# Will this change to a Trainium2 kernel pass its check?

The kernel runs 3 model parts in a row (internlm, longf, tinymoe) on the 8 cores of one Trainium2 chip. It is written with Tile and Bass and kept as a source tree under src/, which a build step joins into one file. The check builds it, runs it in the instruction-level simulator with the race detector on, and compares the outputs with a reference. The source before the change passes.

## The change

~~~diff
--- a/src/common/program.py
+++ b/src/common/program.py
@@ -11,6 +11,7 @@
         self.marks = Marks(tc)
         self.stream = Stream(tc, self.marks)
         self.flips = Banks(self.arena, [0, 1])
+        self.spread = Banks(self.arena, [2, 3, 4, 5])
         self.pairs = Banks(self.arena, [2, 3])
         self.wide = Banks(self.arena, [2, 3, 4, 5], width=2)
         self.turns = Banks(self.arena, [5, 4])
--- a/src/internlm/attention.py
+++ b/src/internlm/attention.py
@@ -30,12 +30,12 @@
     count = i + 1
     turned = plan.weightsT.take()
     for g, engine in enumerate(engines):
-        bank = k.turns.take("turn", [P, count, P], BF16)
+        bank = (k.flips if count == TILES else k.turns).take("turn", [P, count, P], BF16)
         flip(k.nc, bank, [plan.weighted[i][g][:, j, :] for j in range(count)], k.consts.ident)
         copy(k.nc, engine, turned[:, :count, g, :], bank[:])
     plan.weighted[i] = turned
 def mix_values(k, plan, i):
-    out = k.mixes.take("mix", [HEAD, QUERIES, P], F32)
+    out = (k.sums if i == TILES - 1 else k.mixes).take("mix", [HEAD, QUERIES, P], F32)
     chain(k.nc, out[:], [(plan.v[:, j, :], plan.weighted[i][:, j]) for j in range(i + 1)])
     plan.mixed[i] = plan.mix.take()
     copy(k.nc, "act", plan.mixed[i][:], out[:])
--- a/src/internlm/loads.py
+++ b/src/internlm/loads.py
@@ -13,7 +13,7 @@
         yield Load(tile, tile[:], k.ins[f"internlm_{name}"][rows, :].rearrange("(i p) e -> p i e", p=P))
 def first_loads(k, plan):
     x = [Load(plan.x[i], plan.x[i][:], k.ins["internlm_x"][i * P : (i + 1) * P, :]) for i in range(TILES)]
-    yield Load(plan.gain_raw, plan.gain_raw[:], k.ins["internlm_g_a"][:].rearrange("(p s) -> p s", s=STEPS), "scalar")
+    yield Load(plan.gain_row, plan.gain_row[:], k.ins["internlm_g_a"][:].unsqueeze(0), "scalar")
     yield x[0]
     yield from projection_loads(k, plan, 0, (1, 2))
     yield x[1]
--- a/src/internlm/plan.py
+++ b/src/internlm/plan.py
@@ -1,4 +1,4 @@
-from src.common.arena import A, C, D, Ring
+from src.common.arena import A, B, C, D, Ring
 from src.common.memory import GATHERED, WORK, WORK_END, X_OWN, Y_ALL
 from src.common.types import BF16, CORES, F32, P
 from src.internlm.config import (
@@ -42,14 +42,15 @@
         self.far = k.nc.dram_tensor("far", [CORES, P, PACK], BF16)
         self.first_xT = a.sbuf("first_xT", [P, STEPS, P], BF16, A + 8192, "attn1-attn2")
         self.near_part = s.ring("near_part", [P, READ], BF16, 2, "attn1-attn2")
-        self.far_part = Ring(a, "far_part", [P, CORES, BOTH], BF16, A + 28_672, 2, "proj1-attn2")
         self.junk = Ring(a, "junk", [P, WIDTH], BF16, A + 24_576, 1, "load-attn1")
+        self.xg = Ring(a, "xg", [P, WIDTH], BF16, A + 28_672, 2, "load-attn1")
+        self.gain = a.sbuf("gain", [P, WIDTH], BF16, B + 25_600, "load-attn1")
+        self.gain_row = a.sbuf("gain_row", [1, WIDTH], BF16, B + 29_696, "load")
+        self.far_part = Ring(a, "far_part", [P, CORES, BOTH], BF16, B + 25_600, 2, "proj1-attn2")
         s = k.area(WORK, WORK_END)
         self.angles = [
             [s.take(name, [P, len(part), HEAD // 2], BF16, "load-attn1") for name in ("cos", "sin")] for part in ANGLE_PARTS
         ]
-        self.gain_raw = s.take("gain_raw", [P, STEPS], BF16, "load")
-        self.gain = s.take("gain", [P, STEPS], F32, "load-attn1")
         self.root = s.take("root", [P, TILES], F32, "load-attn1")
         self.mean_square = s.take("mean_square", [P, TILES], F32, "load-attn1")
         self.raw = s.ring("raw", [P, TURNED, HEAD], BF16, 1, "attn1")
@@ -61,7 +62,7 @@
         self.weightsT = s.ring("weightsT", [P, TILES, QUERIES, P], BF16, 1, "attn1")
         self.small = s.ring("small", [P, 4, QUERIES], F32, 4, "attn1")
         self.mix = k.area(X_OWN, Y_ALL).ring("mix", [P, QUERIES, P], BF16, TILES, "attn1-attn2")
-        self.flipped, self.projected, self.raws, self.heads = {}, {}, {}, {}
+        self.scaled, self.flipped, self.projected, self.raws, self.heads = {}, {}, {}, {}, {}
         self.scores, self.scored, self.weighted, self.mixed = {}, {}, {}, {}
     def angles_of(self, i):
         part = next(n for n, tiles in enumerate(ANGLE_PARTS) if i in tiles)
--- a/src/internlm/tokens.py
+++ b/src/internlm/tokens.py
@@ -2,18 +2,18 @@
 from src.common.evac import copy
 from src.common.norms import inverse_root, mean_square
 from src.common.pe import flip
-from src.common.types import BF16, P
-from src.internlm.config import CHUNKS, EPS, FAR_COLUMNS, NEAR_COLUMNS, READ, STEPS, WIDTH, spot
+from src.common.types import ALU, BF16, F32, P
+from src.internlm.config import EPS, FAR_COLUMNS, NEAR_COLUMNS, READ, STEPS, WIDTH, spot
 HALF = STEPS // 2
-def widen_gain(k, plan):
-    k.nc.vector.tensor_copy(plan.gain[:], plan.gain_raw[:])
-def scale_weights(k, plan, chunk, weights):
-    size = STEPS // CHUNKS
-    for n in range(size):
-        gain = plan.gain[:, chunk * size + n : chunk * size + n + 1]
-        for w in weights:
-            rows = plan.w[chunk][w][:, n, :]
-            k.nc.vector.tensor_scalar_mul(rows, rows, gain)
+def spread_gain(k, plan):
+    size = WIDTH // 4
+    for n in range(4):
+        columns, bank = slice(n * size, (n + 1) * size), k.spread.take("gain", [P, size], F32)
+        k.nc.tensor.matmul(bank[:], lhsT=k.consts.row(0, 1, P), rhs=plan.gain_row[:, columns], start=True, stop=True)
+        copy(k.nc, ("dve", "act")[n % 2], plan.gain[:, columns], bank[:])
+def scale_tokens(k, plan, i):
+    plan.scaled[i] = plan.xg.take()
+    k.nc.vector.tensor_tensor(plan.scaled[i][:], plan.x[i][:], plan.gain[:], ALU.mult)
 def statistics(k, plan, i, core):
     one = slice(i, i + 1)
     mean_square(k.nc, plan.mean_square[:, one], plan.x[i][:], WIDTH, plan.junk.take()[:])
@@ -24,7 +24,7 @@
         k.nc.gpsimd.tensor_copy(mine[:, FAR_COLUMNS:], plan.x[i][:, bass.ds(core * NEAR_COLUMNS, NEAR_COLUMNS)])
 def flip_tokens(k, plan, i):
     xT = plan.flipped[i] = plan.xT.take() if i else plan.first_xT
-    blocks = plan.x[i][:].rearrange("t (p s) -> t s p", s=STEPS)
+    blocks = plan.scaled[i][:].rearrange("t (p s) -> t s p", s=STEPS)
     for half, engine in enumerate(("dve", "act")):
         bank = k.flips.take("flip", [P, HALF, P], BF16)
         flip(k.nc, bank, [blocks[:, half * HALF + s, :] for s in range(HALF)], k.consts.ident)
--- a/src/schedule.py
+++ b/src/schedule.py
@@ -60,8 +60,8 @@
             "load_w_o": lambda: self.load(loads1.output_loads(k, p, self.core)),
             "stats": lambda i: tokens1.statistics(k, p, i, self.pool_core),
             "flip": lambda i: tokens1.flip_tokens(k, p, i),
-            "widen_gains": lambda: tokens1.widen_gain(k, p),
-            "scale": lambda c, *weights: tokens1.scale_weights(k, p, c, weights),
+            "spread_gain": lambda: tokens1.spread_gain(k, p),
+            "scale": lambda i: tokens1.scale_tokens(k, p, i),
             "kv": kv,
             "q": q,
             "raise_heads": lambda i: qkv1.scale_heads(k, p, i),
--- a/src/score.py
+++ b/src/score.py
@@ -7,7 +7,7 @@
     return lambda *numbers, after=None: Step(name, numbers, after)
 stats = step("stats")
 flip = step("flip")
-widen_gains = step("widen_gains")
+spread_gain = step("spread_gain")
 score = step("score")
 scale = step("scale")
 load_w_o = step("load_w_o")
@@ -72,33 +72,35 @@
 load_lift = step("load_lift")
 load_lower = step("load_lower")
 INTERNLM = (
-    wake(36), widen_gains(), flip(0), stats(0), scale(0, 1, 2), load_w_o(), load_biases(), load_rows(), load_lift(0, 0),
-    kv(0, 0), flip(1), stats(1), scale(1, 1, 2), kv(0, 1), raise_key(), turn_key(), load_heads(),
-    kv(1, 0), kv(1, 1), flip_key(), flip(2), stats(2), scale(0, 0), q(1, 0), scale(1, 0), q(1, 1), raise_heads(1), turn(1), kv(2, 0),
+    spread_gain(), wake(20), scale(0), flip(0), stats(0), load_w_o(), load_biases(), load_rows(), load_lift(1, 0),
+    kv(0, 0), scale(1), flip(1), stats(1), kv(0, 1), raise_key(), turn_key(), scale(2), load_heads(),
+    kv(1, 0), kv(1, 1), flip_key(), flip(2), stats(2), q(1, 0), q(1, 1), scale(3), raise_heads(1), turn(1), kv(2, 0),
     flip(3), stats(3), kv(2, 1), flip_heads(1), q(2, 0), score(1), begin_weights(1), q(2, 1), raise_heads(2), end_weights(1), turn(2),
-    kv(3, 0), late_consts(), near_consts(), kv(3, 1), flip_weights(1), q(3, 0), flip_heads(2), mix(1), q(3, 1), raise_heads(3),
-    score(2), begin_weights(2), turn(3), near_part(1, "act", "act"), q(0, 0), flip_heads(3), end_weights(2), score(3),
-    flip_weights(2, "act", "act"), begin_weights(3), mix(2), q(0, 1), end_weights(3), flip_weights(3), near_part(2), mix(3), wake(5),
-    near_part(3), raise_query(), turn_query(),
+    kv(3, 0), late_consts(), kv(3, 1), flip_weights(1), scale(4), q(3, 0), flip_heads(2), mix(1), q(3, 1), raise_heads(3),
+    score(2), begin_weights(2), turn(3), near_part(1, "act", "act"), flip(4), flip_heads(3), end_weights(2), score(3), near_consts(),
+    flip_weights(2, "act", "act"), begin_weights(3), kv(4, 0), mix(2), kv(4, 1), end_weights(3), flip_weights(3), near_part(2), mix(3), q(4, 0),
+    near_part(3), q(4, 1), raise_heads(4), turn(4),
 )
 CROSSING = (
-    near_sum(1), flip(4), near_sum(2), near_sum(3), mark_sent(1), load_lift(0, 1, after=1), load_lower(0),
-    stats(4), flip2(0), project2(0), flip2(1), flip_heads2(0), project2(1), flip_heads2(1), flip2(2), project2(2), flip_heads2(2),
+    near_sum(1), wake(8), near_sum(2), wake(8), near_sum(3), mark_sent(1), load_lift(1, 1, after=1), load_lift(0, 1),
+    flip_heads(4), score(4), flip2(0), begin_weights(4), project2(0), flip2(1), flip_heads2(0), project2(1), stats(4), flip_heads2(1), flip2(2),
+    project2(2), flip_heads2(2),
 )
 LONGF = (
-    near_attend(0), near_attend(1), near(0), kv(4, 0), near_attend(2), near_attend(3), mark_sent(2), load_lift(1, after=2), load_small(),
-    kv(4, 1), q(4, 0), q(4, 1), flip_rows(), flip_query(), raise_heads(4), score(0), begin_weights(0),
-    near(1), turn(4), end_weights(0), near(2), far_part(1, "act"), near(3), near(4), near(5), near(6),
-    flip_weights(0), flip_heads(4), mix(0), score(4), begin_weights(4),
-    near(7), mark_sent(3), load_lift(2, 1, after=3), load_lift(2, 0), end_weights(4), flip_weights(4), wake(8), mix(4), widen_gain(),
+    near_attend(0), near_attend(1), end_weights(4), near(0), flip_weights(4), near_attend(2), mix(4), near_attend(3), mark_sent(2),
+    load_lift(0, 0, after=2), load_lower(0), load_small(),
+    near_part(4), q(0, 0), q(0, 1), flip_rows(), raise_query(), turn_query(), weigh2(0),
+    near(1), flip_query(), near(2), far_part(1, "act"), near(3), near(4), wake(4), near(5), near(6), near_sum(4),
+    weigh2(1), score(0), wake(8),
+    near(7), mark_sent(3), load_lift(2, 1, after=3), load_lift(2, 0), begin_weights(0), far_part(2), end_weights(0), flip2(3), project2(3),
+    flip_weights(0), flip_heads2(3), mix(0), far_part(3), widen_gain(),
 )
 TINYMOE = (
-    flip3(), near_part(4), lift(0, 0), scales(), lift(0, 1), far_part(2), factors(), lift(0, 2), lift(0, 3),
-    load_lift(3), near_sum(4), gate(0), weigh2(0), lift(1, 0), flip_weights2(0), far_part(3), lift(1, 1), mix2(0), weigh2(1),
-    lift(1, 2), flip_weights2(1), far_part(4), lift(1, 3), mix2(1), gate(1), flip2(3), far_part(0), load_lower(1), project2(3), lift(2, 0),
-    flip_heads2(3), lift(2, 1), load_own(), links(0), weigh2(2), weigh2(3), lift(2, 2), flip_weights2(2), lift(2, 3), flip_weights2(3),
-    mix2(2), mix2(3), own(0), load_lower(2), spread_norm(0), gate(2), spread_norm(1), lower(0), load_lift(4), load_lower(3), far_sum(1), far_sum(2), far_sum(3),
-    lower(1), far_sum(4), far_sum(0), own(1), load_lower(4), own(2), expert(3), own_lift(0), own_lift(1), own_lift(2),
+    flip3(), flip_weights2(0), mix2(0), weigh2(2), flip_weights2(1), lift(0, 0), mix2(1), lift(0, 1), far_part(4), far_part(0), load_own(), links(0),
+    flip_weights2(2), weigh2(3), mix2(2), lift(0, 2), lift(0, 3), flip_weights2(3), mix2(3), own(0), load_lower(1), load_lift(3),
+    load_lower(2), lift(1, 0), scales(), far_sum(1), lift(1, 1), lift(1, 2), factors(), gate(0), lift(1, 3), gate(1), far_sum(2),
+    spread_norm(0), spread_norm(1), lower(0), far_sum(3), lift(2, 0), lift(2, 1), own(1), lift(2, 2), lift(2, 3), own(2), mark_sent(6),
+    load_lift(4, after=6), load_lower(3), load_lower(4), far_sum(4), gate(2), lower(1), far_sum(0), expert(3), own_lift(0), own_lift(1), own_lift(2),
     own_lower(0), own_lower(1), own_lower(2), own(3), own_lower(3), own_lower(4), own_lower(5), own(4), links(1), send_far(),
     store_near(1, 2, 3, 4), expert(4), own(5), store_far(), lower(4), finish(0), own(6), own(7), finish(1), finish(2),
 )
--- a/src/tinymoe/plan.py
+++ b/src/tinymoe/plan.py
@@ -4,11 +4,11 @@
 from src.tinymoe.config import COLUMNS, EXPERTS, HIDDEN, HIDDEN_STEPS, SOURCE_WIDTH, STEPS, TOKENS, WIDTH
 MATRIX = 12_288
 PLACES = (
+    (A, "crit2-moe", A + 2 * MATRIX, "attn2-moe"),
     (B, "load-moe", B + 2 * MATRIX, "crit2-moe"),
-    (A, "crit2-moe", A + 2 * MATRIX, "crit2-moe"),
     (C + MATRIX, "ffn2-moe", C, "moe"),
+    (A, "moe2", A + 2 * MATRIX, "moe2"),
     (B, "moe2", B + 2 * MATRIX, "moe2"),
-    (A, "moe2", A + 2 * MATRIX, "moe2"),
 )
 class Plan:
     def __init__(self, k):
~~~

## Review

Nothing has been read yet beyond the diff, which moves PSUM banks, SBUF tiles and the order of the score. How does src/common/arena.py turn a start, a span and a ring into live memory?

~~~text
$ cat -n src/common/arena.py | sed -n '1,64p'
1	from math import prod
2	from src.common.types import BYTES
3	SLOT = 36_864
4	A, B, C, D = (n * SLOT for n in range(4))
5	SMALL = 4 * SLOT
6	END = 212_800
7	BANK = 2048
8	PHASES = ("load", "attn1", "proj1", "attn2", "crit2", "ffn2", "moe", "moe2", "out")
9	def size_of(shape, dtype):
10	    return -(-prod(shape[1:]) * BYTES[dtype] // 32) * 32
11	class Arena:
12	    def __init__(self, tc, stack):
13	        self.pool = stack.enter_context(tc.sbuf_pool(name="arena", bufs=1))
14	        self.banks = stack.enter_context(tc.psum_pool(name="banks", bufs=1))
15	        self.spots = []
16	        self.count = 0
17	    def fresh(self, name):
18	        self.count += 1
19	        return f"{name}_{self.count}"
20	    def claim(self, name, at, size, life):
21	        first, last = (PHASES.index(x) for x in (life.split("-") * 2)[:2])
22	        assert at % 32 == 0 and at + size <= END, (name, at, size)
23	        for other, lo, hi, since, until in self.spots:
24	            clash = at < hi and lo < at + size and first <= until and since <= last
25	            assert not clash, f"{name} and {other} share bytes"
26	        self.spots.append((name, at, at + size, first, last))
27	    def put(self, name, shape, dtype, at):
28	        label = self.fresh(name)
29	        return self.pool.tile(list(shape), dtype, name=label, tag=label, offset=at)
30	    def sbuf(self, name, shape, dtype, at, life):
31	        self.claim(name, at, size_of(shape, dtype), life)
32	        return self.put(name, shape, dtype, at)
33	    def psum(self, name, shape, dtype, bank):
34	        assert bank + -(-prod(shape[1:]) * BYTES[dtype] // BANK) <= 8, name
35	        label = self.fresh(name)
36	        return self.banks.tile(list(shape), dtype, name=label, tag=label, offset=bank * BANK)
37	class Area:
38	    def __init__(self, arena, start, end):
39	        self.arena, self.at, self.end = arena, start, end
40	    def _room(self, name, shape, dtype, count=1):
41	        at = self.at
42	        self.at += size_of(shape, dtype) * count
43	        assert self.at <= self.end, f"{name} ends at {self.at}, past {self.end}"
44	        return at
45	    def take(self, name, shape, dtype, life):
46	        return self.arena.sbuf(name, shape, dtype, self._room(name, shape, dtype), life)
47	    def ring(self, name, shape, dtype, count, life):
48	        return Ring(self.arena, name, shape, dtype, self._room(name, shape, dtype, count), count, life)
49	class Banks:
50	    def __init__(self, arena, banks, width=1):
51	        self.arena, self.places, self.turn = arena, banks[::width], 0
52	    def take(self, name, shape, dtype):
53	        bank = self.places[self.turn % len(self.places)]
54	        self.turn += 1
55	        return self.arena.psum(name, shape, dtype, bank)
56	class Ring:
57	    def __init__(self, arena, name, shape, dtype, at, count, life):
58	        self.arena, self.name, self.shape, self.dtype, self.at, self.count, self.turn = arena, name, list(shape), dtype, at, count, 0
59	        self.size = size_of(shape, dtype)
60	        arena.claim(name, at, self.size * count, life)
61	    def take(self):
62	        at = self.at + self.size * (self.turn % self.count)
63	        self.turn += 1
64	        return self.arena.put(self.name, self.shape, self.dtype, at)
~~~

arena.py line 25 asserts on overlapping bytes with overlapping phases, and line 55 makes a fresh tile on a rotating bank. schedule.py is where the steps of the score are likely bound to functions. How are steps run?

~~~text
$ cat -n src/schedule.py | sed -n '1,80p'
1	from contextlib import ExitStack
2	from src import score
3	from src.common.exchange import exchange
4	from src.common.pe import keep_warm
5	from src.common.program import Program
6	from src.common.types import ENGINE, F32, P
7	from src.internlm import attention as attention1
8	from src.internlm import loads as loads1
9	from src.internlm import output as output1
10	from src.internlm import qkv as qkv1
11	from src.internlm import tokens as tokens1
12	from src.internlm.plan import Plan as Plan1
13	from src.longf import attention as attention2
14	from src.longf import loads as loads2
15	from src.longf import near, own
16	from src.longf import params as params2
17	from src.longf import qkv as qkv2
18	from src.longf import tokens as tokens2
19	from src.longf.plan import Plan as Plan2
20	from src.tinymoe import experts as experts3
21	from src.tinymoe import loads as loads3
22	from src.tinymoe import output as output3
23	from src.tinymoe import tokens as tokens3
24	from src.tinymoe.pipeline import Pipeline
25	from src.tinymoe.plan import Plan as Plan3
26	LATER_SENDS = 8
27	class Schedule:
28	    def __init__(self, k):
29	        self.k = k
30	        self.one, self.two, self.three = Plan1(k), Plan2(k), Plan3(k)
31	        self.links = ExitStack()
32	        self.link = self.mark = None
33	        self.steps = self.internlm() | self.longf() | self.tinymoe()
34	    def connect(self, outs, sends, stream=None, spare=0):
35	        self.links.close()
36	        self.link = self.links.enter_context(exchange(self.k.tc, outs, sends, stream, spare))
37	    def play(self, steps):
38	        for step in steps:
39	            self.mark = step.after
40	            self.steps[step.name](*step.numbers)
41	    def load(self, loads):
42	        self.k.stream.load(loads, self.mark)
43	    def begin(self):
44	        self.load(loads1.first_loads(self.k, self.one))
45	        self.core, self.pool_core = self.k.nc.sync.partition_id(), self.k.nc.gpsimd.partition_id()
46	        one, two = self.one, self.two
47	        arrivals = (*one.near_parts.values(), *one.y_near.values(), *one.far_parts, two.near_mix_all, two.near_parts, two.near_out_rows)
48	        self.connect([t[:] for t in arrivals], len(arrivals), spare=LATER_SENDS)
49	    def internlm(self):
50	        k, p = self.k, self.one
51	        def kv(i, c):
52	            if c == 0:
53	                qkv1.open_bank(k, p, i)
54	            qkv1.project(k, p, i, c, (1, 2), c == 0, (i, c) == (0, 1))
55	        def q(i, c):
56	            if (i, c) == (0, 0):
57	                qkv1.open_bank(k, p, i)
58	            qkv1.project(k, p, i, c, (0,), (i, c) == (0, 0), c == 1)
59	        return {
60	            "load_w_o": lambda: self.load(loads1.output_loads(k, p, self.core)),
61	            "stats": lambda i: tokens1.statistics(k, p, i, self.pool_core),
62	            "flip": lambda i: tokens1.flip_tokens(k, p, i),
63	            "widen_gains": lambda: tokens1.widen_gain(k, p),
64	            "scale": lambda c, *weights: tokens1.scale_weights(k, p, c, weights),
65	            "kv": kv,
66	            "q": q,
67	            "raise_heads": lambda i: qkv1.scale_heads(k, p, i),
68	            "raise_key": lambda: qkv1.scale_heads(k, p, 0, qkv1.KEY),
69	            "raise_query": lambda: qkv1.scale_heads(k, p, 0, qkv1.QUERY),
70	            "turn": lambda i: qkv1.turn_heads(k, p, i),
71	            "turn_key": lambda: qkv1.turn_heads(k, p, 0, qkv1.KEY),
72	            "turn_query": lambda: qkv1.turn_heads(k, p, 0, qkv1.QUERY),
73	            "flip_key": lambda: qkv1.flip_heads(k, p, 0, qkv1.KEY),
74	            "flip_query": lambda: qkv1.flip_heads(k, p, 0, qkv1.QUERY),
75	            "flip_heads": lambda i: qkv1.flip_heads(k, p, i),
76	            "weigh": lambda i: attention1.weigh(k, p, i),
77	            "begin_weights": lambda i: attention1.begin_weights(k, p, i),
78	            "end_weights": lambda i: attention1.end_weights(k, p, i),
79	            "flip_weights": lambda i, *engines: attention1.flip_weights(k, p, i, engines or ("dve", "act")),
80	            "score": lambda i: attention1.score_heads(k, p, i),
~~~

schedule.py line 39 keeps a step's after in self.mark, line 42 hands that mark to the stream, and begin loads first_loads. Which banks do flips, turns, sums and mixes cover in src/common/program.py, and which of them may share banks?

~~~text
$ cat -n src/common/program.py | sed -n '1,28p'
1	from src.common.arena import END, SMALL, Area, Arena, Banks
2	from src.common.consts import Consts
3	from src.common.order import Marks
4	from src.common.stream import Stream
5	CONSTANTS_END = SMALL + 1376
6	class Program:
7	    def __init__(self, tc, ins, outs, stack):
8	        self.tc, self.nc, self.ins, self.outs = tc, tc.nc, ins, outs
9	        self.arena = Arena(tc, stack)
10	        self.consts = Consts(self.nc, Area(self.arena, SMALL, CONSTANTS_END))
11	        self.marks = Marks(tc)
12	        self.stream = Stream(tc, self.marks)
13	        self.flips = Banks(self.arena, [0, 1])
14	        self.pairs = Banks(self.arena, [2, 3])
15	        self.wide = Banks(self.arena, [2, 3, 4, 5], width=2)
16	        self.turns = Banks(self.arena, [5, 4])
17	        self.mixes = Banks(self.arena, [5])
18	        self.heads = Banks(self.arena, [7, 6])
19	        self.parts = Banks(self.arena, [4, 5])
20	        self.far = Banks(self.arena, [6, 7])
21	        self.near = Banks(self.arena, [2, 3])
22	        self.scores = Banks(self.arena, [4, 5, 0, 1, 0, 1, 0, 1, 0, 1])
23	        self.sums = Banks(self.arena, [6, 7])
24	        self.lifts = Banks(self.arena, [2, 3, 4, 5])
25	        self.lone = Banks(self.arena, [0])
26	        self.own = Banks(self.arena, [0, 4, 5])
27	    def area(self, start=CONSTANTS_END, end=END):
28	        return Area(self.arena, start, end)
~~~

program.py lists the bank groups by name. Hazards to check: bytes shared by far_part; banks. What does src/internlm/plan.py place in A and B?

~~~text
$ cat -n src/internlm/plan.py | sed -n '1,68p'
1	from src.common.arena import A, C, D, Ring
2	from src.common.memory import GATHERED, WORK, WORK_END, X_OWN, Y_ALL
3	from src.common.types import BF16, CORES, F32, P
4	from src.internlm.config import (
5	    ANGLE_PARTS,
6	    BOTH,
7	    CHUNKS,
8	    FAR_COLUMNS,
9	    HEAD,
10	    OWN,
11	    PACK,
12	    QUERIES,
13	    READ,
14	    ROWS,
15	    STEPS,
16	    TILES,
17	    TURNED,
18	    WEIGHTS,
19	    WIDTH,
20	)
21	class Plan:
22	    def __init__(self, k):
23	        a = k.arena
24	        tiles = range(TILES)
25	        self.x = [a.sbuf("x", [P, WIDTH], BF16, C + 4096 * i, "load-attn2" if i == TILES - 1 else "load-attn1") for i in tiles]
26	        s, self.w = k.area(C + 20_480, C + 36_864), [[None] * len(WEIGHTS) for _ in range(CHUNKS)]
27	        for w in (1, 2, 0):
28	            for c in range(CHUNKS):
29	                name, width = WEIGHTS[w]
30	                self.w[c][w] = s.take(name, [P, STEPS // CHUNKS, width], BF16, "load-attn2")
31	        self.xT = Ring(a, "xT", [P, STEPS, P], BF16, A, 2, "attn1")
32	        s = k.area(GATHERED, D + 36_864)
33	        self.near_parts = {i: s.take("near_parts", [P, READ], BF16, "load-attn2") for i in tiles if i}
34	        self.far_parts = [s.take("far_parts", [P, CORES, FAR_COLUMNS if i else BOTH], BF16, "load-crit2") for i in tiles]
35	        self.w_o = s.take("w_o", [P, QUERIES, WIDTH], BF16, "load-crit2")
36	        s = k.area(Y_ALL, Y_ALL + 20_480)
37	        self.y_near = {i: s.take("y_near", [P, READ], BF16, "load-attn2") for i in tiles if i}
38	        self.y_rows = {i: s.take("y_rows", [ROWS, READ], BF16, "attn1-ffn2") for i in tiles if i}
39	        self.x_rows = s.take("x_rows", [OWN, READ], BF16, "load-attn2")
40	        self.x_far = s.take("x_far", [P, PACK], BF16, "load-moe")
41	        self.y_far = s.take("y_far", [P, PACK], BF16, "crit2-moe")
42	        self.far = k.nc.dram_tensor("far", [CORES, P, PACK], BF16)
43	        self.first_xT = a.sbuf("first_xT", [P, STEPS, P], BF16, A + 8192, "attn1-attn2")
44	        self.near_part = s.ring("near_part", [P, READ], BF16, 2, "attn1-attn2")
45	        self.far_part = Ring(a, "far_part", [P, CORES, BOTH], BF16, A + 28_672, 2, "proj1-attn2")
46	        self.junk = Ring(a, "junk", [P, WIDTH], BF16, A + 24_576, 1, "load-attn1")
47	        s = k.area(WORK, WORK_END)
48	        self.angles = [
49	            [s.take(name, [P, len(part), HEAD // 2], BF16, "load-attn1") for name in ("cos", "sin")] for part in ANGLE_PARTS
50	        ]
51	        self.gain_raw = s.take("gain_raw", [P, STEPS], BF16, "load")
52	        self.gain = s.take("gain", [P, STEPS], F32, "load-attn1")
53	        self.root = s.take("root", [P, TILES], F32, "load-attn1")
54	        self.mean_square = s.take("mean_square", [P, TILES], F32, "load-attn1")
55	        self.raw = s.ring("raw", [P, TURNED, HEAD], BF16, 1, "attn1")
56	        self.qk = s.ring("qk", [P, TURNED, HEAD], BF16, 1, "attn1")
57	        self.part = s.ring("part", [P, 2, TURNED, HEAD], BF16, 1, "attn1")
58	        self.qkT = s.take("qkT", [P, TILES, TURNED, P], BF16, "attn1")
59	        self.v = s.take("v", [P, TILES, HEAD], BF16, "attn1")
60	        self.weights = s.ring("weights", [P, TILES, P], BF16, 2, "attn1")
61	        self.weightsT = s.ring("weightsT", [P, TILES, QUERIES, P], BF16, 1, "attn1")
62	        self.small = s.ring("small", [P, 4, QUERIES], F32, 4, "attn1")
63	        self.mix = k.area(X_OWN, Y_ALL).ring("mix", [P, QUERIES, P], BF16, TILES, "attn1-attn2")
64	        self.flipped, self.projected, self.raws, self.heads = {}, {}, {}, {}
65	        self.scores, self.scored, self.weighted, self.mixed = {}, {}, {}, {}
66	    def angles_of(self, i):
67	        part = next(n for n, tiles in enumerate(ANGLE_PARTS) if i in tiles)
68	        return [t[:, i - ANGLE_PARTS[part][0], :] for t in self.angles[part]]
~~~

plan.py puts xT in A to A+8192, first_xT at A+8192, far_part at A+28672 before the change, and junk at A+24576 with life load-attn1. Which parts of A and B does an expert occupy in src/tinymoe/plan.py?

~~~text
$ cat -n src/tinymoe/plan.py | sed -n '1,44p'
1	from src.common.arena import A, B, C, D
2	from src.common.memory import GATHERED, WORK, WORK_END
3	from src.common.types import BF16, CORES, F32, P
4	from src.tinymoe.config import COLUMNS, EXPERTS, HIDDEN, HIDDEN_STEPS, SOURCE_WIDTH, STEPS, TOKENS, WIDTH
5	MATRIX = 12_288
6	PLACES = (
7	    (B, "load-moe", B + 2 * MATRIX, "crit2-moe"),
8	    (A, "crit2-moe", A + 2 * MATRIX, "crit2-moe"),
9	    (C + MATRIX, "ffn2-moe", C, "moe"),
10	    (B, "moe2", B + 2 * MATRIX, "moe2"),
11	    (A, "moe2", A + 2 * MATRIX, "moe2"),
12	)
13	class Plan:
14	    def __init__(self, k):
15	        a = k.arena
16	        self.gate, self.up, self.down = [], [], []
17	        for lift, lift_life, lower, lower_life in PLACES:
18	            self.gate.append(a.sbuf("gate", [P, STEPS, HIDDEN], BF16, lift, lift_life))
19	            self.up.append(a.sbuf("up", [P, STEPS, HIDDEN], BF16, lift + MATRIX, lift_life))
20	            self.down.append(a.sbuf("down", [P, HIDDEN_STEPS, WIDTH], BF16, lower, lower_life))
21	        s = k.area(WORK + 2048, WORK_END - 3296)
22	        self.gated = s.ring("gated", [P, HIDDEN_STEPS, TOKENS], F32, 2, "moe-moe2")
23	        self.lifted = s.ring("lifted", [P, HIDDEN_STEPS, TOKENS], F32, 2, "moe-moe2")
24	        self.hT = s.take("hT", [P, STEPS, TOKENS], BF16, "moe-moe2")
25	        self.root = s.take("root3", [P, TOKENS], F32, "moe-moe2")
26	        self.factor = s.take("factor", [P, EXPERTS, TOKENS], F32, "moe-moe2")
27	        source = SOURCE_WIDTH // P
28	        d = k.area(D + 3520, GATHERED)
29	        self.scale = d.take("scale3", [TOKENS, 1], F32, "moe")
30	        self.high = d.take("high", [TOKENS, 1], BF16, "moe")
31	        self.low = d.take("low", [TOKENS, 1], F32, "moe")
32	        self.scales = d.take("scales", [TOKENS, 2, TOKENS], BF16, "moe")
33	        self.yT = d.take("yT", [P, source, TOKENS], BF16, "moe-moe2")
34	        self.squares = d.take("squares", [P, source, TOKENS], BF16, "moe")
35	        self.hidden = k.area(D, D + 1536).ring("hidden3", [P, HIDDEN_STEPS, TOKENS], BF16, 2, "moe-moe2")
36	        s = k.area(WORK_END - 128, WORK_END)
37	        self.gain_raw = s.take("gain3", [P, STEPS // 2, 2], BF16, "attn2-moe2")
38	        self.gain = s.take("gain3_wide", [P, STEPS // 2, 2], F32, "attn2-moe2")
39	        self.gates = s.take("gates", [TOKENS, EXPERTS], BF16, "attn2-moe2")
40	        s = k.area(GATHERED + 6144, GATHERED + 20_480)
41	        self.parts = s.take("parts3", [TOKENS, CORES, COLUMNS], BF16, "ffn2-out")
42	        self.y_all = s.take("y3_all", [TOKENS, CORES, COLUMNS], BF16, "ffn2-out")
43	        self.total = s.take("total3", [TOKENS, COLUMNS], BF16, "ffn2-out")
44	        self.part = a.sbuf("part3", [TOKENS, WIDTH], BF16, C, "moe2-out")
~~~

The expert places are in tinymoe/plan.py. Which banks do open_bank, project, scale_heads and flip_heads of src/internlm/qkv.py take?

~~~text
$ cat -n src/internlm/qkv.py | sed -n '1,44p'
1	from src.common.evac import copy, scaled
2	from src.common.pe import flip
3	from src.common.types import ALU, BF16, F32, P
4	from src.internlm.config import CHUNKS, HEAD, QKV, QUERIES, STEPS, TURNED, WEIGHTS
5	QUERY, KEY = range(QUERIES), range(QUERIES, TURNED)
6	SIZE = STEPS // CHUNKS
7	def spot(weight):
8	    at = sum(width for _, width in WEIGHTS[:weight])
9	    return slice(at, at + WEIGHTS[weight][1])
10	def open_bank(k, plan, i):
11	    plan.projected[i] = k.heads.take("qkv", [P, QKV], F32)
12	def project(k, plan, i, chunk, weights, start, stop):
13	    out, xT = plan.projected[i], plan.flipped[i]
14	    for n in range(SIZE):
15	        for w in weights:
16	            first, last = (n, w) == (0, weights[0]), (n, w) == (SIZE - 1, weights[-1])
17	            rhs = plan.w[chunk][w][:, n, :]
18	            lhsT = xT[:, chunk * SIZE + n, :]
19	            k.nc.tensor.matmul(out[:, spot(w)], lhsT=lhsT, rhs=rhs, start=start and first, stop=stop and last, skip_group_check=True)
20	def scale_heads(k, plan, i, heads=range(TURNED)):
21	    some, root, qkv = slice(heads[0], heads[-1] + 1), plan.root[:, i : i + 1], plan.projected[i]
22	    raw = plan.raws[i] = plan.raw.take()
23	    wide = qkv[:, heads[0] * HEAD : (heads[-1] + 1) * HEAD]
24	    scaled(k.nc, "act", raw[:, some].rearrange("t h e -> t (h e)"), wide, root)
25	    if heads[-1] == KEY[0]:
26	        scaled(k.nc, "act", plan.v[:, i, :], qkv[:, TURNED * HEAD :], root)
27	def turn_heads(k, plan, i, heads=range(TURNED)):
28	    nc, count, some = k.nc, len(heads), slice(heads[0], heads[-1] + 1)
29	    raw, part, qk = plan.raws[i], plan.part.take(), plan.qk.take()
30	    views = (raw[:, some], part[:, 0, some], part[:, 1, some], qk[:, some])
31	    pairs, straight, crossed, out = (t.rearrange("t h (two e) -> t h two e", two=2) for t in views)
32	    cos, sin = plan.angles_of(i)
33	    cos = cos.unsqueeze(1).unsqueeze(1).to_broadcast([P, count, 2, HEAD // 2])
34	    sin = sin.unsqueeze(1).to_broadcast([P, count, HEAD // 2])
35	    nc.vector.tensor_tensor(straight, pairs, cos, ALU.mult)
36	    for half in range(2):
37	        nc.vector.tensor_tensor(crossed[:, :, half, :], pairs[:, :, 1 - half, :], sin, ALU.mult)
38	    for half, op in enumerate((ALU.subtract, ALU.add)):
39	        nc.vector.tensor_tensor(out[:, :, half, :], straight[:, :, half, :], crossed[:, :, half, :], op)
40	    plan.heads[i] = qk
41	def flip_heads(k, plan, i, heads=range(TURNED)):
42	    bank = k.flips.take("flip", [P, len(heads), P], BF16)
43	    flip(k.nc, bank, [plan.heads[i][:, h, :] for h in heads], k.consts.ident)
44	    copy(k.nc, "dve", plan.qkT[:, i, heads[0] : heads[-1] + 1], bank[:])
~~~

qkv.py gives the projection banks. The change runs near_part(2) and near_part(3) while the qkv bank of tile 4 is open, so which banks do near_part, near_sum and far_part of src/internlm/output.py use?

~~~text
$ cat -n src/internlm/output.py | sed -n '1,63p'
1	from src.common import rows
2	from src.common.evac import copy
3	from src.common.first import on_first
4	from src.common.norms import add_parts
5	from src.common.pe import chain
6	from src.common.types import ALU, CORES, ENGINE, F32, P
7	from src.internlm.config import BANK_OWNERS, BOTH, FAR_COLUMNS, NEAR_COLUMNS, OWN, QUERIES, READ, ROWS, TILES, spot
8	HALVES = rows.columns(0, READ, READ // 2)
9	FAR, FIRST = slice(0, FAR_COLUMNS), slice(FAR_COLUMNS, BOTH)
10	def share(k, banks, plan, i, columns):
11	    bank = banks.take("share", [P, columns.stop - columns.start], F32)
12	    chain(k.nc, bank[:], [(plan.mixed[i][:, g, :], plan.w_o[:, g, columns]) for g in range(QUERIES)])
13	    return bank[:]
14	def near_part(k, link, plan, i, engines=("act", "dve")):
15	    part = plan.near_part.take()
16	    for columns, engine in zip(HALVES, engines):
17	        copy(k.nc, engine, part[:, columns], share(k, k.parts, plan, i, columns))
18	    rows.scatter(link, plan.near_parts[i][:], part[:])
19	def near_sum(k, link, plan, i):
20	    mine = k.consts.ident[:OWN, (i - 1) * ROWS : i * ROWS]
21	    for columns, engine in zip(HALVES, ("act", "dve")):
22	        bank = k.flips.take("sums", [ROWS, READ // 2], F32)
23	        pairs = [(mine, plan.x_rows[:, columns]), (k.consts.owners(), plan.near_parts[i][:, columns])]
24	        chain(k.nc, bank[:], pairs)
25	        copy(k.nc, engine, plan.y_rows[i][:, columns], bank[:])
26	    rows.gather(link, plan.y_near[i][:], plan.y_rows[i][:])
27	def by_owners(columns, width, count):
28	    for first in range(0, CORES, count):
29	        owners = slice(first, min(first + count, CORES))
30	        yield owners, slice(columns + owners.start * width, columns + owners.stop * width)
31	def far_part(k, link, plan, i, engines=("act", "dve")):
32	    part, n = plan.far_part.take(), 0
33	    part = part[:] if i == 0 else part[:, :, FAR]
34	    for width, first, count, mine in ((FAR_COLUMNS, READ, BANK_OWNERS, FAR), (NEAR_COLUMNS, 0, CORES // 2, FIRST))[: 2 if i == 0 else 1]:
35	        for owners, columns in by_owners(first, width, count):
36	            bank = share(k, k.parts if i == 1 else k.far, plan, i, columns)
37	            copy(k.nc, engines[n % len(engines)], part[:, owners, mine], bank.rearrange("t (s c) -> t s c", c=width))
38	            n += 1
39	    link.scatter(plan.far_parts[i][:], part, "R t S c -> S t R c")
40	def far_sum(k, plan, i):
41	    out = plan.y_far[:, spot(i)]
42	    add_parts(k.nc, out, plan.far_parts[i][:])
43	    k.nc.vector.tensor_tensor(out, out, plan.x_far[:, spot(i)], ALU.add)
44	def send_far(link, plan):
45	    plan.landed = link.to_first([plan.far[:, :, :]], [(lambda rank: plan.far[rank, :, :], plan.y_far[:])])
46	def store_near(k, plan, tiles):
47	    def store():
48	        for i in tiles:
49	            k.nc.sync.dma_start(out=k.outs[0][i * P : (i + 1) * P, 0:READ], in_=plan.y_near[i][:])
50	    on_first(k.tc, store)
51	def store_far(k, link, plan):
52	    out, far = k.outs[0], plan.far[1:, :, :].rearrange("r p c -> p r c")
53	    def others(rows, first, width):
54	        return rows[:, first + width : first + CORES * width].rearrange("t (r c) -> t r c", c=width)
55	    def store():
56	        queue = k.nc.sync
57	        for i in range(TILES):
58	            tile = out[i * P : (i + 1) * P, :]
59	            at = spot(i).start
60	            for first, width, at in ((READ, FAR_COLUMNS, at), (0, NEAR_COLUMNS, at + FAR_COLUMNS))[: 1 if i else 2]:
61	                queue.dma_start(out=tile[:, first : first + width], in_=plan.y_far[:, at : at + width])
62	                queue.dma_start(out=others(tile, first, width), in_=far[:, :, at : at + width])
63	    link.collect([plan.landed], store, ENGINE.SP)
~~~

output.py lines 14 to 43 use the parts, flips and far banks. load_lift(0, 0) now writes A from before q(0, 0), which reads first_xT at A+8192. How do Tile's pages say that overlapping tiles of a pool are ordered and released?

~~~text
$ grep -rnE 'offset=|overlap|releas|manual_schedule' docs
(library or docs, not printed)
~~~

The search pointed to docs/trainium-docs/programming-models/02-tile.md, whose lines 46 to 65 are a section on tiles placed by offset: there the first write of a tile is held back until the last use of the tiles that were written before it on the same bytes. Does that wait cover readers of the earlier tile that come later in program order?

~~~text
$ cat -n docs/trainium-docs/programming-models/02-tile.md | sed -n '44,100p'
(library or docs, not printed)
~~~

Lines 46 to 61 of that page answer it: the first write of a tile waits for the last use of tiles written earlier on its bytes, so load_lift(0, 0) waits for q(0, 1). A new hazard: qkv.py lines 24 and 26 read column i of root through the view that line 21 takes, and raise_heads(4) now precedes stats(4). Where does src/internlm/tokens.py write root for tile 4?

~~~text
$ cat -n src/internlm/tokens.py | sed -n '1,31p'
1	import concourse.bass as bass
2	from src.common.evac import copy
3	from src.common.norms import inverse_root, mean_square
4	from src.common.pe import flip
5	from src.common.types import BF16, P
6	from src.internlm.config import CHUNKS, EPS, FAR_COLUMNS, NEAR_COLUMNS, READ, STEPS, WIDTH, spot
7	HALF = STEPS // 2
8	def widen_gain(k, plan):
9	    k.nc.vector.tensor_copy(plan.gain[:], plan.gain_raw[:])
10	def scale_weights(k, plan, chunk, weights):
11	    size = STEPS // CHUNKS
12	    for n in range(size):
13	        gain = plan.gain[:, chunk * size + n : chunk * size + n + 1]
14	        for w in weights:
15	            rows = plan.w[chunk][w][:, n, :]
16	            k.nc.vector.tensor_scalar_mul(rows, rows, gain)
17	def statistics(k, plan, i, core):
18	    one = slice(i, i + 1)
19	    mean_square(k.nc, plan.mean_square[:, one], plan.x[i][:], WIDTH, plan.junk.take()[:])
20	    inverse_root(k.nc, plan.root[:, one], plan.mean_square[:, one], EPS, k.consts.half[:])
21	    mine = plan.x_far[:, spot(i)]
22	    k.nc.gpsimd.tensor_copy(mine[:, :FAR_COLUMNS], plan.x[i][:, bass.ds(core * FAR_COLUMNS + READ, FAR_COLUMNS)])
23	    if i == 0:
24	        k.nc.gpsimd.tensor_copy(mine[:, FAR_COLUMNS:], plan.x[i][:, bass.ds(core * NEAR_COLUMNS, NEAR_COLUMNS)])
25	def flip_tokens(k, plan, i):
26	    xT = plan.flipped[i] = plan.xT.take() if i else plan.first_xT
27	    blocks = plan.x[i][:].rearrange("t (p s) -> t s p", s=STEPS)
28	    for half, engine in enumerate(("dve", "act")):
29	        bank = k.flips.take("flip", [P, HALF, P], BF16)
30	        flip(k.nc, bank, [blocks[:, half * HALF + s, :] for s in range(HALF)], k.consts.ident)
31	        copy(k.nc, engine, xT[:, half * HALF : (half + 1) * HALF, :], bank[:])
~~~

Does any other place in src/ write or read the tile root or mean_square of internlm, so that column 4 could be written before raise_heads(4)?

~~~text
$ grep -rnE '\broot\b|mean_square|def inverse_root|statistics' src
src/tinymoe/tokens.py:32:    root = k.sums.take("root", [P, TOKENS], F32)
src/tinymoe/tokens.py:33:    chain(nc, root[:], [(k.consts.one[:TOKENS, :].to_broadcast([TOKENS, P]), scale) for scale in both])
src/tinymoe/tokens.py:34:    nc.vector.tensor_copy(plan.root[:], root[:])
src/tinymoe/experts.py:19:    nc.vector.tensor_tensor(gated[:], sums[0][:], plan.root[:].unsqueeze(1).to_broadcast(wide), ALU.mult)
src/tinymoe/plan.py:25:        self.root = s.take("root3", [P, TOKENS], F32, "moe-moe2")
src/tinymoe/pipeline.py:16:            (self.scaled, 2): [*banks, plan.root, plan.factor],
src/tinymoe/pipeline.py:28:        root, factor = (t.unsqueeze(1).to_broadcast(WIDE) for t in (plan.root[:], plan.factor[:, x, :]))
src/tinymoe/pipeline.py:30:        nc.vector.tensor_tensor(gated[:], banks[0][:], root, ALU.mult).then_inc(self.scaled, 1)
src/schedule.py:61:            "stats": lambda i: tokens1.statistics(k, p, i, self.pool_core),
src/internlm/tokens.py:3:from src.common.norms import inverse_root, mean_square
src/internlm/tokens.py:17:def statistics(k, plan, i, core):
src/internlm/tokens.py:19:    mean_square(k.nc, plan.mean_square[:, one], plan.x[i][:], WIDTH, plan.junk.take()[:])
src/internlm/tokens.py:20:    inverse_root(k.nc, plan.root[:, one], plan.mean_square[:, one], EPS, k.consts.half[:])
src/internlm/plan.py:53:        self.root = s.take("root", [P, TILES], F32, "load-attn1")
src/internlm/plan.py:54:        self.mean_square = s.take("mean_square", [P, TILES], F32, "load-attn1")
src/internlm/qkv.py:21:    some, root, qkv = slice(heads[0], heads[-1] + 1), plan.root[:, i : i + 1], plan.projected[i]
src/internlm/qkv.py:24:    scaled(k.nc, "act", raw[:, some].rearrange("t h e -> t (h e)"), wide, root)
src/internlm/qkv.py:26:        scaled(k.nc, "act", plan.v[:, i, :], qkv[:, TURNED * HEAD :], root)
src/common/norms.py:2:def mean_square(nc, out, row, width, junk):
src/common/norms.py:4:def inverse_root(nc, out, value, eps, half):
src/common/norms.py:12:    safe, root, shift = (scratch[:, n : n + 1] for n in range(3))
src/common/norms.py:14:    nc.gpsimd.tensor_tensor(root, safe, half, ALU.pow)
src/common/norms.py:15:    nc.vector.scalar_tensor_tensor(shift, mine[:, 0:1], -1.0, root, ALU.mult, ALU.mult)
src/common/norms.py:16:    nc.scalar.activation(outs[0], halves[0], FN.Identity, bias=shift, scale=root)
src/common/norms.py:17:    nc.vector.tensor_scalar(outs[1], halves[1], scalar1=root, scalar2=shift, op0=ALU.mult, op1=ALU.add)
src/common/norms.py:25:    gap, square, var, root, mean, shift = (scratch[:, n : n + 1] for n in range(12, 18))
src/common/norms.py:34:    nc.gpsimd.tensor_tensor(root, var, half, ALU.pow)
src/common/norms.py:36:    nc.vector.scalar_tensor_tensor(shift, mean, -1.0, root, ALU.mult, ALU.mult)
src/common/norms.py:37:    nc.scalar.activation(out, z, FN.Identity, bias=shift, scale=root)
~~~

The grep over src/ was complete: tokens.py line 20 writes internlm root column i and qkv.py lines 21 to 26 read it, so raise_heads(4) precedes its writer. How do the library files treat a read of SBUF that nothing has written?

~~~text
$ grep -rnE '[Uu]ninit|[Uu]nwritten|never written|read before' lib/concourse
(library or docs, not printed)
~~~

bass_interp_rust.pyi lines 461 to 463 say that with check_uninitialized_reads on, which is its default, a read of bytes that nothing has written raises. The open question is whether raise_heads(4) ahead of stats(4) makes the run stop on root.

## Verdict

1. The change scales tokens instead of weights, moves tiles and banks, and moves tile 4's projections from LONGF into INTERNLM.
2. Before, stats(4) stood in CROSSING and raise_heads(4) in LONGF, so root column 4 was written first. Now raise_heads(4) stands in the last line of INTERNLM, ahead of turn(4), and stats(4) still stands in CROSSING, after project2(1).
3. tokens.py line 20 writes root[:, i:i+1]; qkv.py lines 21 to 26 read that column for i=4. The grep over src/ shows no other writer of internlm's root. In the score the write follows the read, so no step before raise_heads(4) supplies column 4. By bass_interp_rust.pyi lines 461 to 463, such a read raises while check_uninitialized_reads is on, its default.
4. SBUF: load_lift(0, 0) precedes q(0, 0), a reader of first_xT at A+8192, but 02-tile.md line 48 makes the first write wait for the last use. far_part starts at B+25600, and down[1] loads after far_part(0).
5. Banks: tile 4's qkv uses heads, near_part uses 4 and 5, mix(4) uses sums; no forward wait was found there.
6. Still open: exchange.py, pipeline.py, the loads files and mark 6 were not read, so a queue block is not closed. The root read weighs most and likely fires as a bad read.

Forecast: bad read.

## The check

~~~text
tile_stack_internlm_longf_tinymoe.py: 40 modules, 1567 lines
E   concourse.bass_interp.WorkerFailure: Worker process crashed during simulation: 4 (exit code 1), 7 (exit code 1)
E   Worker 4 raised RuntimeError: Attempt to read data for sbuf tensor root_47_157 (id: 52) accessed memory that's uninitialized [len(self.mem_ids) = 237]
E   caused by RuntimeError: in instruction I-980: OpDebugInfo(OpDebugInfoData { op_name: None, tensorizer_id: None, filename: Some("tile_stack_internlm_longf_tinymoe.py"), lineno: Some(712), bass_funcname: Some("common_evac__scaled"), kernel_name: Some("test_tile_stack_internlm_longf_tinymoe:timed_kernel"), 
E   (The other workers' errors are in this exception's `raised`, and on stderr.)
1 failed
~~~

## Finding the cause

The run answered the question: worker 4 stopped on uninitialized bytes of root_47 in instruction I-980, called from common_evac__scaled, the function that qkv.py line 24 calls. Which column and which caller does check.log name for that instruction?

~~~text
$ grep -rnE 'root_47|I-980|uninitialized|scale_heads|raise_heads' check.log
17:RuntimeError: in instruction I-980: OpDebugInfo(OpDebugInfoData { op_name: None, tensorizer_id: None, filename: Some("tile_stack_internlm_longf_tinymoe.py"), lineno: Some(712), bass_funcname: Some("common_evac__scaled"), kernel_name: Some("test_tile_stack_internlm_longf_tinymoe:tim
33:RuntimeError: Attempt to read data for sbuf tensor root_47_157 (id: 52) accessed memory that's uninitialized [len(self.mem_ids) = 237]
35:RuntimeError: in instruction I-980: OpDebugInfo(OpDebugInfoData { op_name: None, tensorizer_id: None, filename: Some("tile_stack_internlm_longf_tinymoe.py"), lineno: Some(712), bass_funcname: Some("common_evac__scaled"), kernel_name: Some("test_tile_stack_internlm_longf_tinymoe:tim
51:RuntimeError: Attempt to read data for sbuf tensor root_47_157 (id: 52) accessed memory that's uninitialized [len(self.mem_ids) = 237]
66:E   Worker 4 raised RuntimeError: Attempt to read data for sbuf tensor root_47_157 (id: 52) accessed memory that's uninitialized [len(self.mem_ids) = 237]
67:E   caused by RuntimeError: in instruction I-980: OpDebugInfo(OpDebugInfoData { op_name: None, tensorizer_id: None, filename: Some("tile_stack_internlm_longf_tinymoe.py"), lineno: Some(712), bass_funcname: Some("common_evac__scaled"), kernel_name: Some("test_tile_stack_internlm_lon
~~~

The step order decides the fix, so where do stats(4), raise_heads(4) and their neighbours stand in the changed score.py?

~~~text
$ grep -rnE 'stats\(|raise_heads\(4\)|near_part\(3\)|q\(4, 0\)' src/score.py
75:    spread_gain(), wake(20), scale(0), flip(0), stats(0), load_w_o(), load_biases(), load_rows(), load_lift(1, 0),
76:    kv(0, 0), scale(1), flip(1), stats(1), kv(0, 1), raise_key(), turn_key(), scale(2), load_heads(),
77:    kv(1, 0), kv(1, 1), flip_key(), flip(2), stats(2), q(1, 0), q(1, 1), scale(3), raise_heads(1), turn(1), kv(2, 0),
78:    flip(3), stats(3), kv(2, 1), flip_heads(1), q(2, 0), score(1), begin_weights(1), q(2, 1), raise_heads(2), end_weights(1), turn(2),
81:    flip_weights(2, "act", "act"), begin_weights(3), kv(4, 0), mix(2), kv(4, 1), end_weights(3), flip_weights(3), near_part(2), mix(3), q(4, 0),
82:    near_part(3), q(4, 1), raise_heads(4), turn(4),
86:    flip_heads(4), score(4), flip2(0), begin_weights(4), project2(0), flip2(1), flip_heads2(0), project2(1), stats(4), flip_heads2(1), flip2(2),
~~~

Moving stats(4) earlier also moves its mean_square and inverse_root, so which engines do these two use in src/common/norms.py?

~~~text
$ cat -n src/common/norms.py | sed -n '1,12p'
1	from src.common.types import ALU, FN
2	def mean_square(nc, out, row, width, junk):
3	    nc.scalar.activation(junk, row, FN.Square, scale=width**-0.5, accum_out=out)
4	def inverse_root(nc, out, value, eps, half):
5	    nc.gpsimd.tensor_scalar_add(out, value, eps)
6	    nc.gpsimd.tensor_tensor(out, out, half, ALU.pow)
7	def row_stats(nc, out, pieces, scratch):
8	    for n, piece in enumerate(pieces):
9	        nc.vector.bn_stats(scratch[:, 6 * n : 6 * n + 6], piece)
10	    nc.vector.bn_aggr(out, scratch[:, : 6 * len(pieces)])
11	def standardize(nc, outs, halves, mine, eps, scratch, half):
12	    safe, root, shift = (scratch[:, n : n + 1] for n in range(3))
~~~

norms.py lines 2 to 6 answer the question: mean_square runs on the scalar engine and inverse_root on GpSimd. check.log named scaled on root_47 but no column. score.py line 82 holds raise_heads(4) and line 86 stats(4). Does the check pass once stats(4) stands ahead of raise_heads(4)?

The message names uninitialized bytes of root_47, read by instruction I-980 from common_evac__scaled. scale_heads in src/internlm/qkv.py takes the view root[:, i:i+1] at line 21 and reads it at lines 24 and 26. The source writer of that column is inverse_root, called at line 20 of src/internlm/tokens.py by the step stats(i). In the changed src/score.py, raise_heads(4) stands at line 82, at the end of INTERNLM, while stats(4) stands at line 86 in CROSSING. Before the change, raise_heads(4) came in LONGF, after stats(4). The new line with q(4, 1), raise_heads(4), turn(4) moved the reader ahead and left the writer behind, so column 4 is read before its write. The printed lines name no column; column 4 follows from this order.

~~~diff
--- a/src/score.py
+++ b/src/score.py
@@ -79,11 +79,11 @@
     kv(3, 0), late_consts(), kv(3, 1), flip_weights(1), scale(4), q(3, 0), flip_heads(2), mix(1), q(3, 1), raise_heads(3),
     score(2), begin_weights(2), turn(3), near_part(1, "act", "act"), flip(4), flip_heads(3), end_weights(2), score(3), near_consts(),
     flip_weights(2, "act", "act"), begin_weights(3), kv(4, 0), mix(2), kv(4, 1), end_weights(3), flip_weights(3), near_part(2), mix(3), q(4, 0),
-    near_part(3), q(4, 1), raise_heads(4), turn(4),
+    stats(4), near_part(3), q(4, 1), raise_heads(4), turn(4),
 )
 CROSSING = (
     near_sum(1), wake(8), near_sum(2), wake(8), near_sum(3), mark_sent(1), load_lift(1, 1, after=1), load_lift(0, 1),
-    flip_heads(4), score(4), flip2(0), begin_weights(4), project2(0), flip2(1), flip_heads2(0), project2(1), stats(4), flip_heads2(1), flip2(2),
+    flip_heads(4), score(4), flip2(0), begin_weights(4), project2(0), flip2(1), flip_heads2(0), project2(1), flip_heads2(1), flip2(2),
     project2(2), flip_heads2(2),
 )
 LONGF = (
~~~

The build likely succeeds and the uninitialized read of root should go away, because raise_heads(4) now follows the write of column 4. The check likely passes; a block in the queues and links of files not read, such as exchange.py and pipeline.py, stays the main doubt.

~~~text
tile_stack_internlm_longf_tinymoe.py: 40 modules, 1567 lines
Relative error of output 0 in the simulator: 4.048e-03
Relative error of output 1 in the simulator: 7.064e-03
Relative error of output 2 in the simulator: 8.037e-03
1 passed
~~~

The fix was run again with one part left out at a time (lines of the changed kernel):
- src/score.py:82: needed; without it: E   concourse.bass_interp.WorkerFailure: Worker process crashed during simulation: 8 (exit code 1)
- src/score.py:86: not needed, the check passes without it.

What is left of the fix, which passes:

~~~diff
--- a/src/score.py
+++ b/src/score.py
@@ -79,7 +79,7 @@
     kv(3, 0), late_consts(), kv(3, 1), flip_weights(1), scale(4), q(3, 0), flip_heads(2), mix(1), q(3, 1), raise_heads(3),
     score(2), begin_weights(2), turn(3), near_part(1, "act", "act"), flip(4), flip_heads(3), end_weights(2), score(3), near_consts(),
     flip_weights(2, "act", "act"), begin_weights(3), kv(4, 0), mix(2), kv(4, 1), end_weights(3), flip_weights(3), near_part(2), mix(3), q(4, 0),
-    near_part(3), q(4, 1), raise_heads(4), turn(4),
+    stats(4), near_part(3), q(4, 1), raise_heads(4), turn(4),
 )
 CROSSING = (
     near_sum(1), wake(8), near_sum(2), wake(8), near_sum(3), mark_sent(1), load_lift(1, 1, after=1), load_lift(0, 1),
~~~

## Why

In the changed src/score.py, raise_heads(4) stands at line 82, in INTERNLM, while stats(4) follows at line 86, in CROSSING. scale_heads in src/internlm/qkv.py reads column i of the SBUF tile root at lines 24 and 26; inverse_root, called at line 20 of src/internlm/tokens.py, writes that column. The run stopped on uninitialized bytes of root_47 in an instruction from common_evac__scaled. The printed lines name no column; column 4 follows from the step order. With stats(4) put ahead of raise_heads(4) the check passed, with the later stats(4) removed or kept; with no stats(4) at all it failed, but that printed line names no tile. In these runs the check passed where a stats(4) came before raise_heads(4), as in the source before the change, and failed where stats(4) came only after it or was missing.

Read before the verdict: src/common/arena.py:1-64, src/schedule.py:1-80, src/common/program.py:1-28, src/internlm/plan.py:1-68, src/tinymoe/plan.py:1-44, src/internlm/qkv.py:1-44, src/internlm/output.py:1-63, docs/trainium-docs/programming-models/02-tile.md:44-100, src/internlm/tokens.py:1-31.
